# Will this change to a Trainium2 kernel pass its check?

The kernel runs 3 model parts in a row (electra, cnx2, lstm) on the 8 cores of one Trainium2 chip. It is written with Tile and Bass and kept as a source tree under src/, which a build step joins into one file. The check builds it, runs it in the instruction-level simulator with the race detector on, and compares the outputs with a reference. The source before the change passes.

## The change

~~~diff
--- a/src/cnx2/conv.py
+++ b/src/cnx2/conv.py
@@ -34,9 +34,9 @@
     norms.stats(k, rows, OWN, EPS, st, mv)
     norms.apply_halves(k, [n[:, :HALF], n[:, HALF:]], rows, OWN, mv)
     norms.turned(k, (2, 3), n, 4, OWN, COLS[b].cols(k, "g"), COLS[b].cols(k, "b"), hT)
-def run(k, b, port):
+def run(k, b):
     banks = conv(k, b)
     spin(k, 4, 8)
     norm(k, b, banks)
-    port.gather(k.sb(f"c{b}_hT")[:], "R p t c -> S p R t c")
+    k.x.gather(f"hTa{b}", k.sb(f"c{b}_hT")[:], "R p t c -> S p R t c")
 
--- a/src/cnx2/down.py
+++ b/src/cnx2/down.py
@@ -4,7 +4,7 @@
 from src.cnx2.config import CT, FM, HALO, OWN, T
 from src.cnx2.plan import COLS
 LEAD = 3
-def run(k, b, port, loads):
+def run(k, b, loads):
     ys, z = k.sb(f"c{b}_ys"), k.sb(f"c{b}_z")
     loads(k.stream.gate(behind=z[:, 0, :1]))
     banks = [k.ps(t, [P, T], F32, "down") for t in range(CT)]
@@ -21,7 +21,7 @@
             halos(k, s, ys)
         s.finished("pe", z, k.sb(f"c{b}_wdown"), k.sb(f"c{b}_sums"), k.sb("ones_f"))
         s.finished("dve", *banks, total, ys, k.sb(f"c{b}_plain"), k.sb(f"c{b}_grn"), k.sb(f"c{b}_li"), COLS[b].tile(k))
-    port.scatter(ys[:].rearrange("p s t c -> p s (t c)"), "R p S c -> S p R c")
+    k.x.scatter(f"yr{b}", ys[:].rearrange("p s t c -> p s (t c)"), "R p S c -> S p R c")
 def mean(k, b, s, total):
     nc, g, li, sums = k.nc, k.sb(f"c{b}_grn"), k.sb(f"c{b}_li"), k.sb(f"c{b}_sums")
     small, v = g[:, 3, :], nc.vector
--- a/src/cnx2/plan.py
+++ b/src/cnx2/plan.py
@@ -20,7 +20,7 @@
         Span(c + "res", (P, CT, cols), F32, "e_out" if b == 0 else "c0_sum", c + "sum"),
         Span(c + "n", (OWN, D), BF16, c + "conv", c + "conv"),
         Span(c + "hT", (P, CT, OWN), BF16, c + "conv", c + "up"),
-        Span(c + "hTa", (P, CORES, CT, OWN), BF16, "e_ffn" if b == 0 else "c0_down", c + "up"),
+        Span(c + "hTa", (P, CORES, CT, OWN), BF16, "begin", c + "up"),
         Span(c + "hid", (P, FM, T), BF16, c + "up", c + "down"),
         Span(c + "sq", (P, T), BF16, c + "up", c + "up"),
         Span(c + "z", (P, FM, T), BF16, c + "up", c + "down"),
@@ -28,9 +28,9 @@
         Span(c + "li", (P, CT), F32, c + "down", c + "down"),
         Span(c + "grn", (P, 4, FM), F32, c + "up", c + "down"),
         Span(c + "sum1", (1, 1), F32, c + "up", c + "down"),
-        Span(c + "sums", (1, CORES, 1), F32, c + "conv", c + "down"),
+        Span(c + "sums", (1, CORES, 1), F32, "begin", c + "down"),
         Span(c + "ys", (P, CORES, CT, cols), BF16, c + "conv", c + "sum"),
-        Span(c + "yr", (P, CORES, CT * cols), BF16, c + "conv", c + "sum"),
+        Span(c + "yr", (P, CORES, CT * cols), BF16, "begin", c + "sum"),
         Span(c + "st", (OWN, 2, 6), F32, c + "conv", c + "conv"),
         Span(c + "mv", (OWN, 4), F32, c + "conv", c + "conv"),
         *COLS[b].spans,
--- a/src/cnx2/up.py
+++ b/src/cnx2/up.py
@@ -3,8 +3,8 @@
 from src.common.types import ACT, ALU, CORES, F32, P
 from src.cnx2.config import CT, EPS, FF, FM, T
 from src.cnx2.plan import COLS
-def run(k, b, port, loads):
-    nc, h, hid = k.nc, k.sb(f"c{b}_hTa"), k.sb(f"c{b}_hid")
+def run(k, b, loads):
+    h, hid = k.sb(f"c{b}_hTa"), k.sb(f"c{b}_hid")
     loads(k.stream.gate(behind=h[:, 0, 0, :1]))
     wide = [k.ps(3 + m, [P, T], F32, "up") for m in range(FM)]
     plain = [k.ps((0, 1, 2, 7)[t], [P, T], F32, "plain") for t in range(4)]
@@ -22,7 +22,7 @@
         s.finished("dve", hid, k.sb(f"c{b}_z"), k.sb(f"c{b}_sq"), k.sb(f"c{b}_grn"))
         s.finished("pool", k.sb("half"))
         s.finished("one", total, k.sb(f"c{b}_sum1"))
-    port.gather(k.sb(f"c{b}_sum1")[:], "R o c -> S o R c")
+    k.x.gather(f"sums{b}", k.sb(f"c{b}_sum1")[:], "R o c -> S o R c")
 def widen(k, b, s, m, ps):
     nc, w, h, hid, g, sq = k.nc, *(k.sb(f"c{b}_{x}") for x in ("wup", "hTa", "hid", "grn", "sq"))
     last = group(k, ps[:, :], [(w[:, t, m * P : (m + 1) * P], h[:, :, t, :]) for t in range(CT)])
--- a/src/common/exchange.py
+++ b/src/common/exchange.py
@@ -3,44 +3,38 @@
 from concourse.replica_groups import get_cc_xor_peer_info
 from src.common.types import CORES, GROUP
 ARMS = 256
-class Port:
-    def __init__(self, c, dst):
-        self.c, self.dst = c, dst
-    def gather(self, src, pattern, **sizes):
-        self._send(src, repeat=pattern, sizes=sizes or None)
-    def scatter(self, src, pattern, **sizes):
-        self._send(src, rearrange=pattern, sizes=sizes or None)
-    def _send(self, src, **word):
-        inc = self.c.remote_dma_broadcast_einops(self.dst, src, remote_sem=self.c.sems[0], **word)
-        self.c.wait_inc(self.c.sems[0], inc, acquire=[self.dst])
-class Exchange:
-    def __init__(self, k):
-        self.k = k
-    @contextmanager
-    def open(self, dst, stream=None):
-        with self.k.tc.collective(replica_groups=GROUP, shared_outs=[dst], sems=1, stream=stream) as c:
-            yield Port(c, dst)
-    @contextmanager
-    def open_rank0(self, slots, stream="out", behind=None):
-        wholes, tc = [whole for whole, _ in slots], self.k.tc
+class Entry:
+    def __init__(self, k, c, buffers):
+        self.k, self.c = k, c
+        self.at = {name: (dst, sem) for (name, dst), sem in zip(buffers.items(), c.sems)}
+    def gather(self, name, src, pattern, **sizes):
+        self._send(name, src, repeat=pattern, sizes=sizes or None)
+    def scatter(self, name, src, pattern, **sizes):
+        self._send(name, src, rearrange=pattern, sizes=sizes or None)
+    def _send(self, name, src, **word):
+        dst, sem = self.at[name]
+        inc = self.c.remote_dma_broadcast_einops(dst, src, remote_sem=sem, **word)
+        self.c.wait_inc(sem, inc, acquire=[dst])
+    def to_rank0(self, name, slot, src, behind=None):
+        (dst, sem), pool = self.at[name], self.k.nc.gpsimd
         if behind is not None:
-            self.k.nc.gpsimd.tensor_copy(self.k.sb("scrap")[:1, :1], behind)
-        with tc.collective(replica_groups=GROUP, shared_outs=wholes, sems=1, stream=stream) as c:
-            def send(sources):
-                for arm in tc.SwitchCoreId([mybir.EngineType.Pool], n=ARMS):
-                    rank = arm.logical % CORES
-                    if rank:
-                        to = peer(arm, rank)
-                        for (_, slot), src in zip(slots, sources):
-                            c.remote_dma(
-                                slot(rank), src, remote_sem=c.sems[0],
-                                pid=to.peer_pid, routing_id=to.peer_routing_id, dma_engine_mask=to.peer_dma_mask,
-                            )
-                    else:
-                        c.wait_entry_barrier(synchronizes=wholes)
-                        queues = sum(peer(arm, r, sender=r).peer_dma_mask.bit_count() for r in range(1, CORES))
-                        c.wait_inc(c.sems[0], queues * len(slots), acquire=wholes)
-            yield send
+            pool.tensor_copy(self.k.sb("scrap")[:1, :1], behind)
+        for arm in self.k.tc.SwitchCoreId([mybir.EngineType.Pool], n=ARMS):
+            rank = arm.logical % CORES
+            if rank:
+                to = peer(arm, rank)
+                self.c.remote_dma(
+                    slot(rank), src, remote_sem=sem,
+                    pid=to.peer_pid, routing_id=to.peer_routing_id, dma_engine_mask=to.peer_dma_mask,
+                )
+            else:
+                queues = sum(peer(arm, r, sender=r).peer_dma_mask.bit_count() for r in range(1, CORES))
+                self.c.wait_inc(sem, queues, acquire=[dst])
 def peer(arm, xor, sender=0):
     return get_cc_xor_peer_info(arm.logical ^ sender, xor, node_id_4=arm.node_id_4)
+@contextmanager
+def entry(k, buffers):
+    with k.tc.collective(replica_groups=GROUP, shared_outs=list(buffers.values()), sems=len(buffers)) as c:
+        k.x = Entry(k, c, buffers)
+        yield
 
--- a/src/common/kernel.py
+++ b/src/common/kernel.py
@@ -1,12 +1,11 @@
 from src.common.arena import Arena
-from src.common.exchange import Exchange
 from src.common.stream import Stream
 class Kernel:
     def __init__(self, tc, ins, outs, stack, spans):
         self.tc, self.nc, self.ins, self.outs = tc, tc.nc, ins, outs
         self.arena = Arena(tc, stack, spans)
         self.stream = Stream(self)
-        self.exchange = Exchange(self)
+        self.x = None
         self._pid, self.flags = None, {}
     @property
     def pid(self):
--- a/src/electra/output.py
+++ b/src/electra/output.py
@@ -11,8 +11,7 @@
     clear_slots(k, k.sb("e_y")[:, 1:, :])
 def send(k, behind):
     y, n = k.sb("e_y"), HEAD + HALO + OWN
-    with k.exchange.open_rank0([(y[:n], lambda r: y[:n, r, :])], behind=behind) as send:
-        send([y[:n, 0, :]])
+    k.x.to_rank0("y0", lambda r: y[:n, r, :], y[:n, 0, :], behind)
 def store(k):
     y, n, out = k.sb("e_y"), HEAD + HALO + OWN, k.outs[0]
     k.nc.sync.dma_start(out=out[:FIRST, :].rearrange("(r p) n -> p r n", p=HEAD), in_=y[:HEAD])
--- a/src/electra/plan.py
+++ b/src/electra/plan.py
@@ -19,7 +19,7 @@
     Span("e_soft", (P, NT, 4), F32, "e_attn", "e_attn"),
     Span("e_oT", (E, T + HALO), BF16, "begin", "e_attn"),
     Span("e_mix", (E, CORES, NR), BF16, "e_attn", "e_proj"),
-    Span("e_mixT", (P, KT, NR), BF16, "e_attn", "e_proj"),
+    Span("e_mixT", (P, KT, NR), BF16, "begin", "e_proj"),
     Span("e_res", (NR, D), BF16, "begin", "e_proj"),
     Span("e_wo", (P, KT, D), BF16, "begin", "e_proj"),
     Span("e_orow", (1, 2 * D), BF16, "begin", "e_ffn"),
--- a/src/electra/proj.py
+++ b/src/electra/proj.py
@@ -32,5 +32,5 @@
 def project(k, sums):
     for c in range(KT):
         sums.add(k.sb("e_mixT")[:, c, :], k.sb("e_wo")[:, c, :], stop=c == KT - 1)
-    norm_transposed(k, sums, "g_a", "b_a", k.sb("e_x1T"), (2, 3, 4), (8, 4))
+    norm_transposed(k, sums, "g_a", "b_a", k.sb("e_x1T"), (2, 3, 4), (8, 2))
 
--- a/src/lstm/mlp.py
+++ b/src/lstm/mlp.py
@@ -1,7 +1,7 @@
 from src.common.matmul import copy, group
 from src.common.types import ACT, F32, P
 from src.lstm.config import FM, H, HT, Q, ROWS
-from src.lstm.plan import COLS, of, stream
+from src.lstm.plan import COLS, of
 def up(k, c, tiles=range(FM)):
     n, hid = of(k, c, "nTa"), of(k, c, "hid")
     for m in tiles:
@@ -15,11 +15,6 @@
         ps = k.ps((7, 4, 5)[n], [P, 512], F32, "mdown")
         group(k, ps[:], [(hid[:, m, :], k.sb(f"l_wmdown{m}")[:, cols]) for m in range(FM)])
         copy(k, ys[:, cols], ps[:], act=n % 2)
-def scatter(k, c, port):
-    port.scatter(of(k, c, "ys")[:], "R (S q) n -> S (R q) n", q=Q)
-def down(k, c, port):
-    partial(k, c)
-    scatter(k, c, port)
-def open_down(k, c):
-    return k.exchange.open(of(k, c, "yr")[:], stream=stream(c))
+def scatter(k, c):
+    k.x.scatter(f"yr{c}", of(k, c, "ys")[:], "R (S q) n -> S (R q) n", q=Q)
 
--- a/src/lstm/norm.py
+++ b/src/lstm/norm.py
@@ -1,18 +1,14 @@
 from src.common import norms
 from src.common.types import BF16
 from src.lstm.config import EPS, HS, HT, Q, ZP
-from src.lstm.plan import COLS, of, stream
+from src.lstm.plan import COLS, of
 def normalize(k, c):
     zr, n, mv = of(k, c, "zr"), of(k, c, "n"), of(k, c, "mv")
     norms.finish(k, zr[:, :, ZP:], Q, EPS, mv)
     norms.apply(k, n[:].rearrange("p (r n) -> p r n", n=HS), zr[:, :, :ZP].bitcast(BF16), Q, mv)
 def turned(k, c):
     norms.turned(k, (5, 6), of(k, c, "n"), HT - 2, Q, COLS.cols(k, "g_m"), COLS.cols(k, "b_m"), of(k, c, "nT"))
-def gather(k, c, port):
-    port.gather(of(k, c, "nT")[:], "R p t c -> S p R t c")
-def turn(k, c, port):
+def turn(k, c):
     turned(k, c)
-    gather(k, c, port)
-def open_turn(k, c):
-    return k.exchange.open(of(k, c, "nTa")[:], stream=stream(c))
+    k.x.gather(f"nTa{c}", of(k, c, "nT")[:], "R p t c -> S p R t c")
 
--- a/src/lstm/output.py
+++ b/src/lstm/output.py
@@ -23,9 +23,11 @@
     close_rows(k, c, open_rows(k, c))
 def clear(k):
     clear_slots(k, k.sb("l_y")[:])
-def open_send(k, parts, stream, behind=None):
-    y = k.sb("l_y")[:, parts.start : parts.stop, :]
-    return k.exchange.open_rank0([(y, lambda r: y[r * Q : (r + 1) * Q])], stream, behind), y[:Q]
+def memory(k, parts):
+    return k.sb("l_y")[:, parts.start : parts.stop, :]
+def send(k, name, parts, behind=None):
+    y = memory(k, parts)
+    k.x.to_rank0(name, lambda r: y[r * Q : (r + 1) * Q], y[:Q], behind)
 def store(k, c):
     k.nc.sync.dma_start(out=k.outs[2][c * ROWS : (c + 1) * ROWS, :], in_=k.sb("l_y")[:, c, :])
 
--- a/src/lstm/plan.py
+++ b/src/lstm/plan.py
@@ -11,17 +11,15 @@
     l = f"l{c}_"
     return [
         Span(l + "z", (ROWS, ZW), F32, "l_recur", "l_out"),
-        Span(l + "zr", (Q, CORES, ZW), F32, "l_recur", "l_out"),
+        Span(l + "zr", (Q, CORES, ZW), F32, "l_begin", "l_out"),
         Span(l + "mv", (Q, 4), F32, "l_recur", "l_out"),
         Span(l + "n", (Q, H), BF16, "l_recur", "l_out"),
         Span(l + "nT", (P, HT, Q), BF16, "l_recur", "l_out"),
-        Span(l + "nTa", (P, CORES, HT, Q), BF16, "l_recur", "l_out"),
+        Span(l + "nTa", (P, CORES, HT, Q), BF16, "l_begin", "l_out"),
         Span(l + "hid", (P, FM, ROWS), BF16, "l_recur", "l_out"),
         Span(l + "ys", (ROWS, H), BF16, "l_recur", "l_out"),
-        Span(l + "yr", (ROWS, H), BF16, "l_recur", "l_out"),
+        Span(l + "yr", (ROWS, H), BF16, "l_begin", "l_out"),
     ]
-def stream(c):
-    return f"rows{c % SETS}"
 def of(k, c, name):
     return k.sb(f"l{c % SETS}_{name}")
 SPANS = [
@@ -37,9 +35,9 @@
     Span("l_iota", (P, CT, HS), F32, "c0_up", "c1_up"),
     Span("l_sel", (P, CT, HS), BF16, "c1_up", "l_out"),
     Span("l_c", (P, CU), F32, "l_begin", "l_recur"),
-    Span("l_xg", (P, CORES, CT, POS), BF16, "c1_down", "l_recur"),
+    Span("l_xg", (P, CORES, CT, POS), BF16, "begin", "l_recur"),
     Span("l_xT", (P, CT, T), BF16, "l_begin", "l_out"),
-    Span("l_h", (P, STEPS + 1, KR, B), BF16, "c1_sum", "l_out"),
+    Span("l_h", (P, STEPS + 1, KR, B), BF16, "l_begin", "l_out"),
     *[Span(f"l_s{i}", (P, GATES, CU), F32, "l_begin", "l_recur") for i in range(2)],
     *[Span(f"l_t{i}", (P, 3, CU), F32, "l_begin", "l_recur") for i in range(2)],
     *[Span(f"l_hb{i}", (P, CU), BF16, "l_begin", "l_recur") for i in range(2)],
@@ -53,6 +51,10 @@
     *COLS.spans,
     *[s for c in range(SETS) for s in part_spans(c)],
 ]
+def buffers(k):
+    slots = {f"h{s}": k.sb("l_h")[:, s + 1].rearrange("p (a j) b -> p a (j b)", j=CH) for s in range(STEPS)}
+    parts = {f"{name}{c}": of(k, c, name)[:] for c in range(PARTS) for name in ("zr", "nTa", "yr")}
+    return slots | parts
 def specs(all8):
     return {
         "lstm_w_o": (None, all8),
--- a/src/lstm/proj.py
+++ b/src/lstm/proj.py
@@ -1,6 +1,6 @@
 from src.common.types import BF16, F32, P
 from src.lstm.config import B, CT, HS, KR, PART, Q, ZP
-from src.lstm.plan import of, stream
+from src.lstm.plan import of
 class Sums:
     def __init__(self, k, c):
         self.k, self.c = k, c
@@ -22,8 +22,7 @@
     z = of(k, c, "z")
     k.nc.vector.bn_stats(z[:, ZP:], ps[:])
     k.nc.scalar.copy(z[:, :ZP].bitcast(BF16), ps[:])
-    with k.exchange.open(of(k, c, "zr")[:], stream=stream(c)) as port:
-        port.scatter(z[:], "R (S q) n -> S q R n", q=Q)
+    k.x.scatter(f"zr{c}", z[:], "R (S q) n -> S q R n", q=Q)
 def open_part(k, c):
     sums = Sums(k, c)
     sums.inputs()
--- a/src/lstm/recur.py
+++ b/src/lstm/recur.py
@@ -1,6 +1,6 @@
 from src.common.warm import spin
 from src.lstm.cell import update
-from src.lstm.config import B, CH, CU, STEPS
+from src.lstm.config import B, CU, STEPS
 from src.lstm.gates import Gates
 REST = 4
 AHEAD = 6
@@ -10,21 +10,19 @@
     gates.state(stop=False)
     return gates
 def run(k, now, arrived, between):
-    h, x = k.sb("l_h"), k.sb("l_xT")
+    x = k.sb("l_xT")
     for step in range(STEPS):
-        slot = h[:, step + 1].rearrange("p (a j) b -> p a (j b)", j=CH)
-        with k.exchange.open(slot, stream="state") as port:
-            now.state() if step else now.inputs(stop=True)
-            arrived(step)
-            then = None
-            if step + 1 < STEPS:
-                rows = slice((step + 1) * B, (step + 2) * B)
-                then = Gates(k, step + 1, lambda t, rows=rows: x[:, t, rows])
-            hs = update(k, step, now.ps, lambda: then and then.inputs(AHEAD))
-            port.gather(hs[:], "R (p a) c -> S (R p) a c", a=CU // 16)
-            if then:
-                then.inputs()
-            now = then
+        now.state() if step else now.inputs(stop=True)
+        arrived(step)
+        then = None
+        if step + 1 < STEPS:
+            rows = slice((step + 1) * B, (step + 2) * B)
+            then = Gates(k, step + 1, lambda t, rows=rows: x[:, t, rows])
+        hs = update(k, step, now.ps, lambda: then and then.inputs(AHEAD))
+        k.x.gather(f"h{step}", hs[:], "R (p a) c -> S (R p) a c", a=CU // 16)
+        if then:
+            then.inputs()
+        now = then
         between(step)
         spin(k, 7, REST)
 
--- a/src/lstm/tail.py
+++ b/src/lstm/tail.py
@@ -8,9 +8,6 @@
         self.sums[c] = proj.open_part(self.k, c)
     def close_proj(self, c):
         proj.close_part(self.k, c, self.sums.pop(c))
-    def turn(self, c):
-        with norm.open_turn(self.k, c) as port:
-            norm.turn(self.k, c, port)
     def arrived(self, step):
         if 0 < step <= c_output.TILES:
             c_output.store(self.k, step - 1, self.k.stream.gate())
@@ -26,7 +23,7 @@
             norm.normalize(k, 0)
             self.open_proj(1)
         elif step == 6:
-            self.turn(0)
+            norm.turn(k, 0)
         elif step == 7:
             mlp.up(k, 0, (0, 1))
         elif step == 8:
@@ -36,9 +33,8 @@
             norm.normalize(k, 1)
             mlp.partial(k, 0)
         elif step == 10:
-            with mlp.open_down(k, 0) as port:
-                mlp.scatter(k, 0, port)
-            self.turn(1)
+            mlp.scatter(k, 0)
+            norm.turn(k, 1)
             self.open_proj(2)
         elif step == 11:
             mlp.up(k, 1)
@@ -46,27 +42,20 @@
         k = self.k
         self.close_proj(2)
         mlp.partial(k, 1)
-        with mlp.open_down(k, 1) as port:
-            mlp.scatter(k, 1, port)
+        mlp.scatter(k, 1)
         output.rows(k, 0)
-        with norm.open_turn(k, 2) as port:
-            norm.normalize(k, 2)
-            norm.turn(k, 2, port)
+        norm.normalize(k, 2)
+        norm.turn(k, 2)
         output.rows(k, 1)
-        opened, src = output.open_send(k, range(2), "out0", behind=plan.of(k, 2, "nTa")[:1, 0, 0, :1])
-        with opened as send:
-            send([src])
-        with mlp.open_down(k, 2) as port:
-            mlp.up(k, 2)
-            mlp.partial(k, 2)
-            mlp.scatter(k, 2, port)
+        output.send(k, "y01", range(2), behind=plan.of(k, 2, "nTa")[:1, 0, 0, :1])
+        mlp.up(k, 2)
+        mlp.partial(k, 2)
+        mlp.scatter(k, 2)
         output.store(k, 0)
         output.store(k, 1)
         banks = output.open_rows(k, 2)
-        opened, src = output.open_send(k, range(2, 3), "out1")
-        with opened as send:
-            spin(k, 2, 8)
-            output.close_rows(k, 2, banks)
-            send([src])
+        spin(k, 2, 8)
+        output.close_rows(k, 2, banks)
+        output.send(k, "y2", range(2, 3))
         output.store(k, 2)
 
--- a/src/schedule.py
+++ b/src/schedule.py
@@ -1,6 +1,7 @@
 from concourse import mybir
 from src.cnx2 import conv, down, plan as c_plan, taps, total, up
 from src.common import consts
+from src.common.exchange import entry
 from src.common.types import ACT, ALL
 from src.common.warm import idle, spin
 from src.electra import attention, ffn, output as e_output, plan as e_plan, proj, qkv
@@ -10,6 +11,9 @@
     return {**e_plan.specs(ALL), **c_plan.specs(ALL), **l_plan.specs(ALL)}
 def spans():
     return [*consts.SPANS, *e_plan.SPANS, *c_plan.SPANS, *l_plan.SPANS]
+def buffers(k):
+    blocks = {f"{name}{b}": k.sb(f"c{b}_{name}")[:] for b in range(2) for name in ("hTa", "sums", "yr")}
+    return {"mixT": k.sb("e_mixT")[:], **blocks, "y0": k.sb("e_y")[:], "xg": k.sb("l_xg")[:]}
 def electra(k):
     e_plan.load_first(k)
     consts.build(k)
@@ -20,22 +24,20 @@
     c_plan.load_mask(k)
     attention.prepare(k)
     e_plan.load_residual(k)
-    e_output.clear(k)
     spin(k, 7, 7)
     k.stage("e_qkv")
     qkv.transpose_x(k)
     spin(k, 7, 3)
     qkv.project(k)
     k.stage("e_attn")
-    with k.exchange.open(k.sb("e_mixT")[:]) as port:
-        attention.attend(k)
-        port.scatter(k.sb("e_mix")[:], "R (p a) S c -> S (R p) a c", a=4)
+    attention.attend(k)
+    k.x.scatter("mixT", k.sb("e_mix")[:], "R (p a) S c -> S (R p) a c", a=4)
     k.nc.scalar.preload_act_table(ACT.Gelu_apprx_tanh)
     k.stage("e_proj")
     e_plan.COLS.build(k, 6)
     ps = proj.open_sums(k)
     c_plan.COLS[0].build(k, 7)
-    spin(k, 5, 12)
+    spin(k, 5, 9)
     proj.project(k, ps)
     k.stage("e_ffn")
     gate = k.stream.gate()
@@ -63,37 +65,35 @@
     ),
 }
 def block(k, b):
-    ex, loads = k.exchange.open, {name: lambda g, f=f: f[b](k, g) for name, f in LOADS.items()}
-    with ex(k.sb(f"c{b}_hTa")[:]) as port:
-        k.stage(f"c{b}_conv")
-        loads["begin"](k.stream.gate())
-        if b == 0:
-            down.prepare(k)
-        conv.run(k, b, port)
+    loads, name = {n: lambda g, f=f: f[b](k, g) for n, f in LOADS.items()}, "l_wback" if b else "l_win"
+    k.stage(f"c{b}_conv")
+    loads["begin"](k.stream.gate())
+    if b == 0:
+        down.prepare(k)
+    conv.run(k, b)
     if b == 0:
         c_plan.COLS[1].build(k, 6)
         e_output.rows(k)
         conv.residual(k)
         taps.bias(k, 1)
         taps.build(k, 1, range(4))
-    name = "l_wback" if b else "l_win"
     place.place_six(k, name, 0, 3 if b else 4)
-    idle(k, 7, 4)
-    with ex(k.sb(f"c{b}_sums")[:]) as port:
-        k.stage(f"c{b}_up")
-        up.run(k, b, port, loads["up"])
+    idle(k, 7, 5)
+    k.stage(f"c{b}_up")
+    up.run(k, b, loads["up"])
     if b:
         begin.select(k)
         e_output.store(k)
     else:
         begin.count(k)
-    with ex(k.sb(f"c{b}_yr")[:]) as port:
-        k.stage(f"c{b}_down")
-        down.run(k, b, port, loads["down"])
+    k.stage(f"c{b}_down")
+    down.run(k, b, loads["down"])
     if b == 0:
         taps.build(k, 1, range(4, 6))
     place.place_six(k, name, 6, 3 if b else 4)
     place.double(k, [f"{name}{t}" for t in range(12)])
+    if b:
+        l_output.clear(k)
     idle(k, 7, 5)
 def cnx2(k):
     block(k, 0)
@@ -101,15 +101,12 @@
     e_output.send(k, k.sb("c0_yr")[:1, 0, :1])
     total.first(k)
     block(k, 1)
-    with k.exchange.open(k.sb("l_xg")[:]) as port:
-        k.stage("c1_sum")
-        total.last(k)
-        port.gather(k.sb("c_yT")[:], "R p t c -> S p R t c")
+    k.stage("c1_sum")
+    total.last(k)
+    k.x.gather("xg", k.sb("c_yT")[:], "R p t c -> S p R t c")
 def lstm(k):
-    k.stage("l_begin")
     place.place(k, "l_bin", act=False)
     place.double(k, ["l_bin"])
-    l_output.clear(k)
     begin.first_state(k)
     l_plan.COLS.build(k, 7)
     k.stage("l_recur")
@@ -123,7 +120,11 @@
 def run(k):
     e = mybir.EngineType
     with k.tc.manual_schedule(engines={e.PE, e.Activation, e.DVE, e.Pool, e.SP}):
-        electra(k)
-        cnx2(k)
-        lstm(k)
+        e_output.clear(k)
+        with entry(k, buffers(k)):
+            electra(k)
+            cnx2(k)
+        k.stage("l_begin")
+        with entry(k, l_plan.buffers(k) | {"y01": l_output.memory(k, range(2)), "y2": l_output.memory(k, range(2, 3))}):
+            lstm(k)
 
~~~

## Review

The diff moves e_output.clear before the entry, ahead of electra, where consts.build and load_first run. Which files define clear_slots and the spans of consts, and who reads or writes e_y, l_y, scrap and the constants?

~~~text
$ grep -rnE 'clear_slots|def clear|"e_y"|"l_y"|"scrap"|"zero|consts\.|def stage|memset' src
src/electra/output.py:1:from src.common.clear import clear as clear_slots
src/electra/output.py:9:    copy(k, k.sb("e_y")[:NR, 0, :], ps[:NR, :], act=True)
src/electra/output.py:10:def clear(k):
src/electra/output.py:11:    clear_slots(k, k.sb("e_y")[:, 1:, :])
src/electra/output.py:13:    y, n = k.sb("e_y"), HEAD + HALO + OWN
src/electra/output.py:17:    y, n, out = k.sb("e_y"), HEAD + HALO + OWN, k.outs[0]
src/electra/plan.py:34:    Span("e_y", (NR, CORES, D), BF16, "begin", "l_recur"),
src/electra/attention.py:37:    k.nc.gpsimd.memset(k.sb("e_oT")[:, T:], 0.0)
src/cnx2/down.py:46:    k.nc.gpsimd.memset(ys[:, 0, :, :HALO], 0.0)
src/cnx2/down.py:47:    k.nc.gpsimd.memset(ys[:, CORES - 1, :, HALO + OWN :], 0.0)
src/schedule.py:12:    return [*consts.SPANS, *e_plan.SPANS, *c_plan.SPANS, *l_plan.SPANS]
src/schedule.py:15:    consts.build(k)
src/common/clear.py:1:def clear(k, slots):
src/common/clear.py:2:    zeros = k.sb("zeros")[: slots.shape[0], :256]
src/common/warm.py:4:    z = k.sb("zeros")
src/common/arena.py:44:    def stage(self, name):
src/common/consts.py:6:    Span("zeros", (P, 512), BF16, "begin", LAST),
src/common/consts.py:12:    Span("scrap", (1, 1), BF16, "begin", LAST),
src/common/consts.py:16:    v.memset(k.sb("zeros")[:], 0.0)
src/common/consts.py:18:    v.memset(k.sb("ones")[:], 1.0)
src/common/consts.py:19:    v.memset(k.sb("ones_f")[:], 1.0)
src/common/consts.py:20:    v.memset(k.sb("minus_half")[:], -0.5)
src/common/consts.py:21:    v.memset(k.sb("half")[:], 0.5)
src/common/exchange.py:27:            self.k.nc.gpsimd.tensor_copy(self.k.sb("scrap")[:1, :1], behind)
src/common/kernel.py:16:    def stage(self, name):
src/lstm/output.py:1:from src.common.clear import clear as clear_slots
src/lstm/output.py:17:    y, out = of(k, c, "yr"), k.sb("l_y")
src/lstm/output.py:24:def clear(k):
src/lstm/output.py:25:    clear_slots(k, k.sb("l_y")[:])
src/lstm/output.py:27:    y = k.sb("l_y")[:, parts.start : parts.stop, :]
src/lstm/output.py:30:    k.nc.sync.dma_start(out=k.outs[2][c * ROWS : (c + 1) * ROWS, :], in_=k.sb("l_y")[:, c, :])
src/lstm/plan.py:52:    Span("l_y", (ROWS, PARTS, H), BF16, "begin", "l_out"),
~~~

The grep answered that clear_slots lives in src/common/clear.py and reads the zeros tile, which src/common/consts.py:16 memsets on the engine bound to v; src/common/consts.py:6 starts its span at begin. The changed run clears before consts.build. What operation and engine does clear.py use to read zeros?

~~~text
$ cat -n src/common/clear.py | sed -n '1,20p'
1	def clear(k, slots):
2	    zeros = k.sb("zeros")[: slots.shape[0], :256]
3	    flat = slots.rearrange("p r n -> p (r n)").rearrange("p (r n) -> p r n", n=zeros.shape[-1])
4	    k.nc.scalar.copy(flat, zeros.unsqueeze(1).to_broadcast(list(flat.shape)))
~~~

The grep answered that src/common/arena.py:44 holds stage and that e_y and zeros both carry spans starting at begin. How does the arena place and allocate tiles, when does a begin tile become available, and does the arena test for a write before a reader gets the tile?

~~~text
$ cat -n src/common/arena.py | sed -n '1,80p'
1	from dataclasses import dataclass
2	import concourse.bass as bass
3	from src.common.stages import ORDER, STAGES
4	from src.common.types import BANK, size_of
5	ALIGN = 64
6	LIMIT = 207 * 1024
7	@dataclass(frozen=True)
8	class Span:
9	    name: str
10	    shape: tuple
11	    dtype: object
12	    born: str
13	    dies: str
14	    @property
15	    def bytes(self):
16	        n = size_of(self.dtype)
17	        for d in self.shape[1:]:
18	            n *= d
19	        return -(-n // ALIGN) * ALIGN
20	    def meets(self, other):
21	        return ORDER[self.born] <= ORDER[other.dies] and ORDER[other.born] <= ORDER[self.dies]
22	def place(spans):
23	    placed, at = [], {}
24	    for s in sorted(spans, key=lambda s: (-s.bytes, ORDER[s.born], s.name)):
25	        assert s.name not in at, s.name
26	        taken = sorted((at[t.name], at[t.name] + t.bytes) for t in placed if s.meets(t))
27	        off = 0
28	        for lo, hi in taken:
29	            if off + s.bytes <= lo:
30	                break
31	            off = max(off, hi)
32	        at[s.name] = off
33	        placed.append(s)
34	    return at
35	class Arena:
36	    def __init__(self, tc, stack, spans):
37	        self.spans = {s.name: s for s in spans}
38	        self.at = place(spans)
39	        self.top = max(self.at[s.name] + s.bytes for s in spans)
40	        assert self.top <= LIMIT, f"the plan needs {self.top} bytes of {LIMIT}"
41	        self.sbuf = stack.enter_context(tc.tile_pool(name="arena", bufs=1))
42	        self.psum = stack.enter_context(tc.tile_pool(name="banks", bufs=1, space=bass.MemoryType.PSUM))
43	        self.tiles, self.count, self.now = {}, 0, 0
44	    def stage(self, name):
45	        assert ORDER[name] >= self.now, name
46	        self.now = ORDER[name]
47	    def __call__(self, name):
48	        s = self.spans[name]
49	        assert ORDER[s.born] <= self.now <= ORDER[s.dies], f"{name} is not in use in stage {STAGES[self.now]}"
50	        if name not in self.tiles:
51	            self.tiles[name] = self.sbuf.tile(list(s.shape), s.dtype, name=name, offset=self.at[name])
52	        return self.tiles[name]
53	    def bank(self, first, shape, dtype, name):
54	        self.count += 1
55	        return self.psum.tile(list(shape), dtype, name=f"{name}_{self.count}", offset=first * BANK)
~~~

The grep answered that src/schedule.py:15 is the call to consts.build, inside electra. In what order do electra, the stages and the clear calls stand before the change, and does anything else write zeros ahead of the moved clear?

~~~text
$ cat -n src/schedule.py | sed -n '1,60p'
1	from concourse import mybir
2	from src.cnx2 import conv, down, plan as c_plan, taps, total, up
3	from src.common import consts
4	from src.common.types import ACT, ALL
5	from src.common.warm import idle, spin
6	from src.electra import attention, ffn, output as e_output, plan as e_plan, proj, qkv
7	from src.lstm import begin, output as l_output, place, plan as l_plan, recur
8	from src.lstm.tail import Tail
9	def specs():
10	    return {**e_plan.specs(ALL), **c_plan.specs(ALL), **l_plan.specs(ALL)}
11	def spans():
12	    return [*consts.SPANS, *e_plan.SPANS, *c_plan.SPANS, *l_plan.SPANS]
13	def electra(k):
14	    e_plan.load_first(k)
15	    consts.build(k)
16	    begin.pick(k)
17	    e_plan.load_rest(k)
18	    for b in range(2):
19	        c_plan.load_params(k, b)
20	    c_plan.load_mask(k)
21	    attention.prepare(k)
22	    e_plan.load_residual(k)
23	    e_output.clear(k)
24	    spin(k, 7, 7)
25	    k.stage("e_qkv")
26	    qkv.transpose_x(k)
27	    spin(k, 7, 3)
28	    qkv.project(k)
29	    k.stage("e_attn")
30	    with k.exchange.open(k.sb("e_mixT")[:]) as port:
31	        attention.attend(k)
32	        port.scatter(k.sb("e_mix")[:], "R (p a) S c -> S (R p) a c", a=4)
33	    k.nc.scalar.preload_act_table(ACT.Gelu_apprx_tanh)
34	    k.stage("e_proj")
35	    e_plan.COLS.build(k, 6)
36	    ps = proj.open_sums(k)
37	    c_plan.COLS[0].build(k, 7)
38	    spin(k, 5, 12)
39	    proj.project(k, ps)
40	    k.stage("e_ffn")
41	    gate = k.stream.gate()
42	    for b in range(2):
43	        c_plan.load_weights(k, b, gate)
44	    l_plan.load_input(k, gate, range(4))
45	    y = ffn.ffn(k)
46	    taps.build(k, 0)
47	    taps.bias(k, 0)
48	    k.stage("e_out")
49	    ffn.finish(k, y)
50	    conv.take(k)
51	LOADS = {
52	    "begin": (
53	        lambda k, g: l_plan.load_input(k, g, range(4, 10)),
54	        lambda k, g: [l_plan.load_state(k, g, range(10, 12)), *(l_plan.load_up(k, g, i) for i in range(4))],
55	    ),
56	    "up": (
57	        lambda k, g: [l_plan.load_offset(k, g), l_plan.load_input(k, g, range(10, 12)), l_plan.load_state(k, g, range(6))],
58	        lambda k, g: [l_plan.load_small(k, g), l_plan.load_proj(k, g), l_plan.load_down(k, g, 0)],
59	    ),
60	    "down": (
~~~

Clear.py line 4 answered: a scalar.copy reads zeros. Schedule.py lines 13-24 show clear used to stand after consts.build; lines shown hold no earlier write. Arena.py lines 47-52 check the stage and make the tile at its first use, and line 40 bounds the plan at 211968 bytes. Does consts.build write zeros before any other use, and on which engine?

~~~text
$ cat -n src/common/consts.py | sed -n '1,45p'
1	from concourse.masks import make_identity
2	from src.common.arena import Span
3	from src.common.stages import LAST
4	from src.common.types import BF16, F32, P
5	SPANS = [
6	    Span("zeros", (P, 512), BF16, "begin", LAST),
7	    Span("ident", (P, P), BF16, "begin", LAST),
8	    Span("ones", (P, 512), BF16, "begin", LAST),
9	    Span("ones_f", (P, P), F32, "begin", LAST),
10	    Span("minus_half", (P, 1), F32, "begin", LAST),
11	    Span("half", (P, 1), F32, "begin", LAST),
12	    Span("scrap", (1, 1), BF16, "begin", LAST),
13	]
14	def build(k):
15	    v = k.nc.vector
16	    v.memset(k.sb("zeros")[:], 0.0)
17	    make_identity(k.nc, k.sb("ident")[:])
18	    v.memset(k.sb("ones")[:], 1.0)
19	    v.memset(k.sb("ones_f")[:], 1.0)
20	    v.memset(k.sb("minus_half")[:], -0.5)
21	    v.memset(k.sb("half")[:], 0.5)
~~~

Arena.py lines 47-52 showed that zeros is a Tile pool tile created at first use, with no test for a prior write. Clear.py line 4 is a read of it. Where do the libraries test a tile or SBUF byte that is read before a write, at build or in simulation?

~~~text
$ grep -rnE '[Uu]ninit|never written|not written|unwritten|before (any|it is|being) writ|without .*writ|poison' lib/concourse
(library or docs, not printed)
~~~

Consts.py line 16 answered: zeros is written there on the vector engine, after the moved clear. The library lines name check_uninitialized_reads in timeline_sim.py:176 and 0xFF poison. What does a tile read ahead of its first writer do in the Tile stubs or the simulator?

~~~text
$ grep -rnE 'check_uninitialized_reads|[Uu]ninitiali[sz]ed|read.before.write|no (prior )?(writer|producer)|never been written|before (its|the) first write' lib/concourse
(library or docs, not printed)
~~~

Consts.py line 16 stands after the moved clear in program order. The Tile page may say how manual_schedule orders a read and a later write. What do the documents say of tiles read before any write and of manual_schedule order?

~~~text
$ grep -rnE '[Uu]ninit|unwritten|before .*writ|manual_schedule|shared_outs|0xFF|NaN' docs
(library or docs, not printed)
~~~

The documents add that in a manual region each listed engine keeps the written order, while Tile adds the waits that the data needs. No line yet shows a build refusal. What does the stub say that the check covers?

~~~text
$ cat -n lib/concourse/bass_interp_rust.pyi | sed -n '1120,1178p'
(library or docs, not printed)
~~~

Arena.py line 40 would refuse before any read of zeros, so the longer spans in the cnx2 hunks matter. The earlier lines did not give their sizes. What do the spans of src/cnx2/plan.py hold, and what are their born stages?

~~~text
$ cat -n src/cnx2/plan.py | sed -n '1,62p'
1	import concourse.bass as bass
2	import numpy as np
3	from src.common.arena import Span
4	from src.common.params import Columns
5	from src.common.types import BF16, CORES, F32, P
6	from src.cnx2.config import BLOCKS, CT, D, FM, FS, HALO, OWN, T, TAPS, WIDE
7	COLS = [
8	    Columns(f"c{b}", dict(taps=TAPS * CT, g=CT, b=CT, b_down=CT, ls=CT, b_up=FM, grn=FM), "begin", "c0_conv", f"c{b}_sum")
9	    for b in range(BLOCKS)
10	]
11	def block_spans(b):
12	    c = f"c{b}_"
13	    cols = WIDE if b == 0 else OWN
14	    return [
15	        Span(c + "wup", (P, CT, FS), BF16, "begin", c + "up"),
16	        Span(c + "wdown", (P, FM, D), BF16, "begin", c + "down"),
17	        Span(c + "diag", (P, CT, TAPS, P), BF16, "begin", c + "conv"),
18	        Span(c + "bl", (P, CT), F32, "begin", c + "sum"),
19	        *([Span(c + "x", (P, CT, WIDE), BF16, "c0_sum", c + "conv")] if b else []),
20	        Span(c + "res", (P, CT, cols), F32, "e_out" if b == 0 else "c0_sum", c + "sum"),
21	        Span(c + "n", (OWN, D), BF16, c + "conv", c + "conv"),
22	        Span(c + "hT", (P, CT, OWN), BF16, c + "conv", c + "up"),
23	        Span(c + "hTa", (P, CORES, CT, OWN), BF16, "e_ffn" if b == 0 else "c0_down", c + "up"),
24	        Span(c + "hid", (P, FM, T), BF16, c + "up", c + "down"),
25	        Span(c + "sq", (P, T), BF16, c + "up", c + "up"),
26	        Span(c + "z", (P, FM, T), BF16, c + "up", c + "down"),
27	        Span(c + "plain", (P, CT, T), F32, c + "up", c + "down"),
28	        Span(c + "li", (P, CT), F32, c + "down", c + "down"),
29	        Span(c + "grn", (P, 4, FM), F32, c + "up", c + "down"),
30	        Span(c + "sum1", (1, 1), F32, c + "up", c + "down"),
31	        Span(c + "sums", (1, CORES, 1), F32, c + "conv", c + "down"),
32	        Span(c + "ys", (P, CORES, CT, cols), BF16, c + "conv", c + "sum"),
33	        Span(c + "yr", (P, CORES, CT * cols), BF16, c + "conv", c + "sum"),
34	        Span(c + "st", (OWN, 2, 6), F32, c + "conv", c + "conv"),
35	        Span(c + "mv", (OWN, 4), F32, c + "conv", c + "conv"),
36	        *COLS[b].spans,
37	    ]
38	SPANS = [
39	    Span("c_mask", (P, WIDE), F32, "begin", "c0_sum"),
40	    Span("c_yT", (P, CT, OWN), BF16, "c1_sum", "l_recur"),
41	    *[Span(f"c_y{i}", (P, D), BF16, "l_recur", "l_recur") for i in range(T // P)],
42	    *block_spans(0),
43	    *block_spans(1),
44	]
45	def specs(all8):
46	    out = {}
47	    for b in range(BLOCKS):
48	        out |= {f"cnx2_w_up{b}": (None, all8), f"cnx2_w_down{b}": (all8, None), f"cnx2_b_up{b}": (all8,), f"cnx2_grn{b}": (all8,)}
49	    return out
50	def load_params(k, b):
51	    i = k.ins
52	    rows = lambda name: i[f"cnx2_{name}{b}"][:].rearrange("(t p) -> t p", p=P)
53	    src = dict(g=rows("g_a"), b=rows("b_a"), b_down=rows("b_down"), ls=rows("ls"), b_up=rows("b_up"), grn=rows("grn"))
54	    src["taps"] = i[f"cnx2_taps{b}"][:, :].rearrange("j (t p) -> (j t) p", p=P)
55	    COLS[b].load(k, src)
56	def load_mask(k):
57	    inside = np.ones((CORES, WIDE), np.float32)
58	    inside[0, :HALO] = inside[-1, -HALO:] = 0.0
59	    table, mask = k.nc.inline_tensor(inside, "c_inside"), k.sb("c_mask")
60	    k.stream.load(mask, [(mask[:], table[bass.ds(k.pid, 1), :].partition_broadcast(P))])
61	def load_weights(k, b, gate):
62	    i, ld = k.ins, k.stream.load
~~~

The cnx2 spans are written in named sizes, and so are those of the electra and lstm hunks; arena.py lines 15-19 turn shapes into bytes. Which spans and integer constants stand in src/lstm?

~~~text
$ grep -rnE '^[A-Z][A-Z0-9_, ]* = |^    \*?\[?Span\(' src/lstm
src/lstm/recur.py:5:REST = 4
src/lstm/recur.py:6:AHEAD = 6
src/lstm/config.py:2:STEPS = 12
src/lstm/config.py:3:B = 32
src/lstm/config.py:4:T = STEPS * B
src/lstm/config.py:5:H = 1536
src/lstm/config.py:6:IN = 768
src/lstm/config.py:7:KT = 2 * IN // P
src/lstm/config.py:8:CT = IN // P
src/lstm/config.py:9:HS = H // CORES
src/lstm/config.py:10:KR = H // P
src/lstm/config.py:11:HT = H // P
src/lstm/config.py:12:GATES = 4
src/lstm/config.py:13:CH = 4
src/lstm/config.py:14:CU = HS // CH
src/lstm/config.py:15:FF = 3072
src/lstm/config.py:16:FS = FF // CORES
src/lstm/config.py:17:FM = FS // P
src/lstm/config.py:18:EPS = 1e-5
src/lstm/config.py:19:POS = 48
src/lstm/config.py:20:PART = 4
src/lstm/config.py:21:PARTS = STEPS // PART
src/lstm/config.py:22:ROWS = PART * B
src/lstm/config.py:23:Q = ROWS // CORES
src/lstm/config.py:24:ZP = HS // 2
src/lstm/config.py:25:ZW = ZP + 6
src/lstm/config.py:26:NW = 2 * HS
src/lstm/config.py:27:NN = H // NW
src/lstm/place.py:2:G = 2
src/lstm/plan.py:7:COLS = Columns("l", dict(b_mup=FM, g_m=HT, b_m=HT), "c1_up", "l_begin", "l_out")
src/lstm/plan.py:8:RAW = (("e_ffn", "c0_conv"), ("c0_conv", "c0_down"), ("c0_up", "c1_conv"), ("c0_down", "c1_down"))
src/lstm/plan.py:9:SETS = 3
src/lstm/plan.py:27:SPANS = [
src/lstm/plan.py:28:    *[Span(f"l_win{t}_raw", (P, GATES, HS), BF16, *RAW[t // 6]) for t in range(KT)],
src/lstm/plan.py:29:    *[Span(f"l_wback{r}_raw", (P, GATES, HS), BF16, *RAW[2 + r // 6]) for r in range(KR)],
src/lstm/plan.py:30:    *[Span(f"l_win{t}", (P, CH, GATES, CU), BF16, RAW[t // 6][1], "l_recur") for t in range(KT)],
src/lstm/plan.py:31:    *[Span(f"l_wback{r}", (P, CH, GATES, CU), BF16, RAW[2 + r // 6][1], "l_recur") for r in range(KR)],
src/lstm/plan.py:32:    Span("l_bin_raw", (1, GATES, HS), BF16, "c1_up", "l_begin"),
src/lstm/plan.py:33:    Span("l_bin", (1, CH, GATES, CU), BF16, "l_begin", "l_recur"),
src/lstm/plan.py:34:    Span("l_h0", (B, H), BF16, "c1_up", "l_begin"),
(58 lines in all)
~~~

The lstm names come from the same kind of files as electra's, where the diff starts e_mixT at begin. Consts.py line 6 keeps zeros from begin to the last stage. Which electra spans and constants add to the bytes that live at begin?

~~~text
$ grep -rnE '^[A-Z][A-Z0-9_, ]* = |^    \*?\[?Span\(' src/electra
src/electra/proj.py:6:HALF = D // 2
src/electra/config.py:2:T = 640
src/electra/config.py:3:NT = T // P
src/electra/config.py:4:D = 512
src/electra/config.py:5:KT = D // P
src/electra/config.py:6:E = D // CORES
src/electra/config.py:7:FF = 2048
src/electra/config.py:8:FT = FF // P
src/electra/config.py:9:EPS = 1e-5
src/electra/config.py:10:SCALE = 0.125
src/electra/config.py:11:FIRST = 256
src/electra/config.py:12:HEAD = FIRST // CORES
src/electra/config.py:13:OWN = (T - FIRST) // CORES
src/electra/config.py:14:HALO = 3
src/electra/config.py:15:WIDE = OWN + 2 * HALO
src/electra/config.py:16:NR = HEAD + WIDE
src/electra/plan.py:6:COLS = Columns("e", dict(b_up=FT, g_a=KT, b_a=KT, g_m=KT, b_m=KT), "begin", "e_proj", "e_out")
src/electra/plan.py:7:PIECES = 4
src/electra/plan.py:8:SPANS = [
src/electra/plan.py:9:    *[Span(f"e_x{t}", (P, D), BF16, "begin", "e_qkv") for t in range(NT)],
src/electra/plan.py:10:    Span("e_xT", (P, KT, T), BF16, "e_qkv", "e_attn"),
src/electra/plan.py:11:    Span("e_wqk", (P, KT, 2 * E), BF16, "begin", "e_qkv"),
src/electra/plan.py:12:    Span("e_wv", (P, KT, E), BF16, "begin", "e_attn"),
src/electra/plan.py:13:    Span("e_brow", (1, 3 * E), BF16, "begin", "e_attn"),
src/electra/plan.py:14:    Span("e_qT", (E, T), BF16, "e_qkv", "e_attn"),
src/electra/plan.py:15:    Span("e_kT", (E, T), BF16, "e_qkv", "e_attn"),
src/electra/plan.py:16:    Span("e_v", (P, NT, E), BF16, "e_qkv", "e_attn"),
src/electra/plan.py:17:    *[Span(f"e_p{i}", (P, T), BF16, "e_attn", "e_attn") for i in range(NT)],
src/electra/plan.py:18:    *[Span(f"e_pT{i}", (P, NT, P), BF16, "e_attn", "e_attn") for i in range(2)],
src/electra/plan.py:19:    Span("e_soft", (P, NT, 4), F32, "e_attn", "e_attn"),
src/electra/plan.py:20:    Span("e_oT", (E, T + HALO), BF16, "begin", "e_attn"),
src/electra/plan.py:21:    Span("e_mix", (E, CORES, NR), BF16, "e_attn", "e_proj"),
src/electra/plan.py:22:    Span("e_mixT", (P, KT, NR), BF16, "e_attn", "e_proj"),
src/electra/plan.py:23:    Span("e_res", (NR, D), BF16, "begin", "e_proj"),
src/electra/plan.py:24:    Span("e_wo", (P, KT, D), BF16, "begin", "e_proj"),
src/electra/plan.py:25:    Span("e_orow", (1, 2 * D), BF16, "begin", "e_ffn"),
src/electra/plan.py:26:    Span("e_n", (NR, D), BF16, "e_proj", "e_out"),
src/electra/plan.py:27:    Span("e_x1T", (P, KT, NR), BF16, "e_proj", "e_ffn"),
src/electra/plan.py:28:    *[Span(f"e_wup{q}", (P, KT, FF // PIECES), BF16, "begin", "e_ffn") for q in range(PIECES)],
src/electra/plan.py:29:    *[Span(f"e_wdown{q}", (P, FT // PIECES, D), BF16, "begin", "e_ffn") for q in range(PIECES)],
(50 lines in all)
~~~

The stub's lines 1131 and 1158-1161 showed that the unwritten-read check is on by default and that SBUF has a shadow memory; its reach over SBUF was not spelled out. The greps gave many sizes and born stages, but not the sum of any stage. Does the changed kernel fail where the moved clear reads zeros?

## Verdict

1. The change takes e_output.clear out of electra (old src/schedule.py:23) and puts it in run, ahead of entry and electra. 2. The clear is nc.scalar.copy from zeros (src/common/clear.py:2-4). The write of zeros is v.memset in consts.build (src/common/consts.py:16), called from electra (src/schedule.py:15). Before, line 15 preceded line 23, so the copy had a writer to wait for. Now the read comes first; the grep over src for memset shows no other writer by that name, and Tile's data waits (docs page 02-tile) can only make the later memset follow the copy. 3. arena.py:47-52 checks the stage and makes the tile, with no test for a write; zeros is born at begin (consts.py:6), so the tile is granted unwritten. 4. The simulator's check_uninitialized_reads defaults to True, so the copy into e_y likely stops the run. A build refusal of a tile read before any write is open, since no line showed one. 5. Memory: lengthened spans such as e_mixT, hTa, yr, sums and l_xg press on the limit of arena.py:6 and 40. The sum of each stage was not worked out, so out of memory stays open, weighed as unlikely. 6. Open too: two long-lived collectives with many semaphores and entry barriers, l_h from l_begin, and the moved l_output.clear, which runs after zeros is written. The bad read weighs most, because it needs none of these to fail.

Forecast: bad read.

## The check

~~~text
tile_stack_electra_cnx2_lstm.py: 45 modules, 1425 lines
E   concourse.bass_interp.WorkerFailure: Worker process crashed during simulation: 1 (exit code 1), 2 (exit code 1), 3 (exit code 1), 4 (exit code 1), 5 (exit code 1), 6 (exit code 1), 7 (exit code 1), 8 (exit code 1)
E   Worker 1 raised RuntimeError: Attempt to read data for sbuf tensor zeros_103 (id: 7) accessed memory that's uninitialized [len(self.mem_ids) = 212]
E   caused by RuntimeError: in instruction I-104: OpDebugInfo(OpDebugInfoData { op_name: None, tensorizer_id: None, filename: Some("tile_stack_electra_cnx2_lstm.py"), lineno: Some(460), bass_funcname: Some("common_clear__clear"), kernel_name: Some("test_tile_stack_electra_cnx2_lstm:timed_kernel"), 
E   (The other workers' errors are in this exception's `raised`, and on stderr.)
1 failed
~~~

## Finding the cause

The run named zeros_103 as uninitialized in common_clear__clear, which answers that the moved clear fails in the simulator and not at the build. A cure that keeps the copy from zeros must put the zeros write first. Where do load_first, consts.build, clear and entry now stand, and what else calls them?

~~~text
$ grep -rnE 'load_first|consts\.build|e_output\.clear|entry\(|electra\(k\)|begin\.pick|class Stream|def build\(|def clear\(' src
src/electra/output.py:10:def clear(k):
src/electra/plan.py:42:def load_first(k):
src/cnx2/taps.py:4:def build(k, b, tiles=range(CT)):
src/schedule.py:17:def electra(k):
src/schedule.py:18:    e_plan.load_first(k)
src/schedule.py:19:    consts.build(k)
src/schedule.py:20:    begin.pick(k)
src/schedule.py:123:        e_output.clear(k)
src/schedule.py:124:        with entry(k, buffers(k)):
src/schedule.py:125:            electra(k)
src/schedule.py:128:        with entry(k, l_plan.buffers(k) | {"y01": l_output.memory(k, range(2)), "y2": l_output.memory(k, range(2, 3))}):
src/common/params.py:19:    def build(self, k, bank):
src/common/clear.py:1:def clear(k, slots):
src/common/stream.py:4:class Stream:
src/common/consts.py:14:def build(k):
src/common/exchange.py:36:def entry(k, buffers):
src/lstm/output.py:24:def clear(k):
~~~

The message places the unwritten read in clear, so its neighbours at the head of the run matter. The diff showed run opening its manual region and the first entry around electra. What exact lines does src/schedule.py now hold from cnx2 to its end?

~~~text
$ cat -n src/schedule.py | sed -n '96,132p'
96	        l_output.clear(k)
97	    idle(k, 7, 5)
98	def cnx2(k):
99	    block(k, 0)
100	    k.stage("c0_sum")
101	    e_output.send(k, k.sb("c0_yr")[:1, 0, :1])
102	    total.first(k)
103	    block(k, 1)
104	    k.stage("c1_sum")
105	    total.last(k)
106	    k.x.gather("xg", k.sb("c_yT")[:], "R p t c -> S p R t c")
107	def lstm(k):
108	    place.place(k, "l_bin", act=False)
109	    place.double(k, ["l_bin"])
110	    begin.first_state(k)
111	    l_plan.COLS.build(k, 7)
112	    k.stage("l_recur")
113	    gates = recur.first_gates(k)
114	    spin(k, 6, 5)
115	    begin.take_input(k)
116	    tail = Tail(k)
117	    recur.run(k, gates, tail.arrived, tail.between)
118	    k.stage("l_out")
119	    tail.rest()
120	def run(k):
121	    e = mybir.EngineType
122	    with k.tc.manual_schedule(engines={e.PE, e.Activation, e.DVE, e.Pool, e.SP}):
123	        e_output.clear(k)
124	        with entry(k, buffers(k)):
125	            electra(k)
126	            cnx2(k)
127	        k.stage("l_begin")
128	        with entry(k, l_plan.buffers(k) | {"y01": l_output.memory(k, range(2)), "y2": l_output.memory(k, range(2, 3))}):
129	            lstm(k)
~~~

If consts.build goes ahead of the clear, load_first may stand on either side of the entry. Where do load_first in src/electra/plan.py and its stream loads stand, and which lines use dma_start or gpsimd?

~~~text
$ grep -rnE 'def load_first|def load_rest|def load\(|def gate\(|k\.stream\.load|dma_start|gpsimd' src
src/electra/output.py:17:    k.nc.sync.dma_start(out=out[:FIRST, :].rearrange("(r p) n -> p r n", p=HEAD), in_=y[:HEAD])
src/electra/output.py:18:    k.nc.sync.dma_start(out=out[FIRST:, :].rearrange("(r p) n -> p r n", p=OWN), in_=y[HEAD + HALO : n])
src/electra/plan.py:42:def load_first(k):
src/electra/plan.py:43:    i, load = k.ins, k.stream.load
src/electra/plan.py:53:def load_rest(k):
src/electra/plan.py:54:    i, load = k.ins, k.stream.load
src/electra/plan.py:67:    res, x, pool = k.sb("e_res"), k.ins["electra_x"], k.nc.gpsimd
src/electra/plan.py:71:    pool.dma_start(out=res[:HEAD, :], in_=x[bass.ds(pid * HEAD, HEAD), :])
src/electra/plan.py:72:    pool.dma_start(out=res[HEAD:hi, :], in_=x[bass.ds(pid * OWN + (FIRST - HALO), OWN + HALO), :])
src/electra/plan.py:73:    pool.dma_start(out=res[hi:, :], in_=x[bass.ds(after, HALO), :])
src/electra/attention.py:30:        k.nc.gpsimd.tensor_copy(k.sb("e_mix")[:, :, :HEAD], heads)
src/electra/attention.py:37:    k.nc.gpsimd.memset(k.sb("e_oT")[:, T:], 0.0)
src/cnx2/down.py:46:    k.nc.gpsimd.memset(ys[:, 0, :, :HALO], 0.0)
src/cnx2/down.py:47:    k.nc.gpsimd.memset(ys[:, CORES - 1, :, HALO + OWN :], 0.0)
src/cnx2/output.py:11:    after(k, k.nc.sync.dma_start(out=k.outs[1][i * P : (i + 1) * P, :], in_=k.sb(f"c_y{i}")[:]), gate, "between exchanges")
src/cnx2/total.py:14:    k.nc.gpsimd.tensor_add(res1[:], res1[:], k.sb("c1_bl")[:].unsqueeze(2).to_broadcast([P, CT, OWN]))
src/cnx2/plan.py:60:    k.stream.load(mask, [(mask[:], table[bass.ds(k.pid, 1), :].partition_broadcast(P))])
src/cnx2/plan.py:62:    i, ld = k.ins, k.stream.load
src/cnx2/conv.py:15:    g, y, res = k.nc.gpsimd, k.sb("e_yT"), k.sb("c0_res")
src/cnx2/taps.py:10:    k.nc.gpsimd.tensor_mul(k.sb(f"c{b}_bl")[:], COLS[b].cols(k, "b_down"), COLS[b].cols(k, "ls"))
src/cnx2/up.py:35:    s.wait(nc.gpsimd, "dve", s.done(square, "dve"))
src/cnx2/up.py:36:    s.done(nc.gpsimd.tensor_tensor(g[:, 1, m : m + 1], total, k.sb("half")[:], ALU.pow), "pool")
src/common/params.py:15:    def load(self, k, sources, gate=None):
src/common/params.py:18:        k.stream.load(raw, [(at(key), sources[key]) for key in self.sizes], gate=gate)
src/common/stream.py:8:    def gate(self, behind=None):
src/common/stream.py:13:    def load(self, tile, pairs, queue="sp", gate=None):
src/common/stream.py:19:                engine.dma_start(out=out, in_=in_).then_inc(sem, 16)
src/common/exchange.py:19:        (dst, sem), pool = self.at[name], self.k.nc.gpsimd
src/common/norms.py:12:    k.nc.gpsimd.tensor_tensor(mv[:, 1:2], mv[:, 1:2], k.sb("minus_half")[:rows, :], ALU.pow)
src/lstm/place.py:6:    k.nc.scalar.copy(out[:], in_) if act else k.nc.gpsimd.tensor_copy(out[:], in_)
src/lstm/output.py:32:    k.nc.sync.dma_start(out=k.outs[2][c * ROWS : (c + 1) * ROWS, :], in_=k.sb("l_y")[:, c, :])
src/lstm/plan.py:70:        k.stream.load(win, [(win[:], w[:, t, :, bass.ds(k.pid * HS, HS)])], gate=gate)
src/lstm/plan.py:75:        k.stream.load(wback, [(wback[:], w[:, r, :, bass.ds(k.pid * HS, HS)])], gate=gate)
src/lstm/plan.py:77:    i, ld, mine = k.ins, k.stream.load, bass.ds(k.pid * HS, HS)
src/lstm/plan.py:87:    k.stream.load(off, [(off[:], table[bass.ds(k.pid, 1), :].partition_broadcast(P))], gate=gate)
src/lstm/plan.py:90:    k.stream.load(wo, [(wo[:], k.ins["lstm_w_o"][:, :].rearrange("(p r) n -> p r n", p=P))], gate=gate)
src/lstm/plan.py:93:    k.stream.load(up, [(up[:], k.ins["lstm_w_mup"][:, :].rearrange("(i t p) n -> i p t n", p=P, t=3)[i])], gate=gate)
src/lstm/plan.py:96:    k.stream.load(down, [(down[:], k.ins["lstm_w_mdown"][m * P : (m + 1) * P, :])], gate=gate)
src/lstm/begin.py:8:        k.nc.gpsimd.tensor_copy(x[:, r], got[:, r])
src/lstm/begin.py:24:    k.nc.gpsimd.iota(k.sb("l_iota")[:], [[P, CT], [-1, HS]], base=0, channel_multiplier=1, allow_small_or_imprecise_dtypes=True)
(41 lines in all)
~~~

The run ended before the collective that entry opens had been shown to work. The diff lists e_y among the shared buffers of the first entry. What do the tile.py docstrings say on when a shared buffer must be last used before the entry signal?

~~~text
$ grep -rnE shared_outs lib/concourse/tile.py
(library or docs, not printed)
~~~

When a shared buffer must be last used before the entry signal stays open. The calls at schedule.py:19 and 123 decide the failure. Does writing the constants ahead of the clear, with the clear still ahead of entry, let the check pass?

The message names zeros_103 in an instruction from common_clear__clear: src/common/clear.py:4 copies zeros with nc.scalar.copy. The change put e_output.clear(k) at src/schedule.py:123, ahead of entry and electra. The write of zeros is the vector memset at src/common/consts.py:16, reached through consts.build at src/schedule.py:19 inside electra, called from line 125. The copy therefore comes first in program order, with no earlier write to wait for, and reads unwritten bytes, as the printed error of worker 1 says. Before the change the clear stood after consts.build in electra. The cure calls consts.build before the clear; the clear stays ahead of the entry, so that the zeros in e_y are written before other cores may be let in.

~~~diff
--- a/src/schedule.py
+++ b/src/schedule.py
@@ -16,7 +16,6 @@
     return {"mixT": k.sb("e_mixT")[:], **blocks, "y0": k.sb("e_y")[:], "xg": k.sb("l_xg")[:]}
 def electra(k):
     e_plan.load_first(k)
-    consts.build(k)
     begin.pick(k)
     e_plan.load_rest(k)
     for b in range(2):
@@ -120,6 +119,7 @@
 def run(k):
     e = mybir.EngineType
     with k.tc.manual_schedule(engines={e.PE, e.Activation, e.DVE, e.Pool, e.SP}):
+        consts.build(k)
         e_output.clear(k)
         with entry(k, buffers(k)):
             electra(k)
~~~

The copy in clear.py:4 now has the memset of consts.py:16 ahead of it, and the uninitialized read of zeros should be gone. The check likely passes. The memory plan was already accepted by the build; the long collectives after the clear have not yet been shown to run through.

~~~text
tile_stack_electra_cnx2_lstm.py: 45 modules, 1425 lines
Relative error of output 0 in the simulator: 4.383e-03
Relative error of output 1 in the simulator: 5.666e-03
Relative error of output 2 in the simulator: 6.750e-03
1 passed
~~~

The fix was run again with one part left out at a time (lines of the changed kernel):
- src/schedule.py:19: not needed, the check passes without it.
- src/schedule.py:123: needed, the last part left.

What is left of the fix, which passes:

~~~diff
--- a/src/schedule.py
+++ b/src/schedule.py
@@ -120,6 +120,7 @@
 def run(k):
     e = mybir.EngineType
     with k.tc.manual_schedule(engines={e.PE, e.Activation, e.DVE, e.Pool, e.SP}):
+        consts.build(k)
         e_output.clear(k)
         with entry(k, buffers(k)):
             electra(k)
~~~

## Why

The change moved e_output.clear(k) out of electra to the head of run in src/schedule.py, ahead of the call to electra, which holds consts.build(k). The clear ends in the scalar.copy of src/common/clear.py:4, which reads the tile zeros; src/common/consts.py:16 writes that tile with a vector memset. The changed kernel stopped in the simulator on an uninitialized read of zeros_103, in an instruction from common_clear__clear. With consts.build(k) also called ahead of the clear, and the later call in electra still in place, the check passed, so this one added call was enough.

To carry away: in these runs the clear of e_y failed where no memset of zeros stood ahead of it in the kernel's order, and held where one did.

Read before the verdict: src/common/clear.py:1-20, src/common/arena.py:1-80, src/schedule.py:1-60, src/common/consts.py:1-45, lib/concourse/bass_interp_rust.pyi:1120-1178, src/cnx2/plan.py:1-62.
